# Will this change to a Trainium2 kernel pass its check?

The kernel runs 3 model parts in a row (ditl, santa, persimmon) on the 8 cores of one Trainium2 chip. It is written with Tile and Bass and kept as a source tree under src/, which a build step joins into one file. The check builds it, runs it in the instruction-level simulator with the race detector on, and compares the outputs with a reference. The source before the change passes.

## The change

~~~diff
--- a/src/common/env.py
+++ b/src/common/env.py
@@ -3,7 +3,7 @@
 class Env:
     def __init__(self, tc, ins, outs, arena):
         self.tc, self.nc, self.ins, self.outs, self.arena = tc, tc.nc, ins, outs, arena
-        self.sems = [[tc.alloc_semaphore(f"{e}{i}") for e in ENGINES] for i in range(2)]
+        self.sems = [[tc.alloc_semaphore(f"{e}{i}") for e in ENGINES] for i in range(3)]
         self.settled = tc.alloc_semaphore("settled")
         self.stream = self.consts = self.pid = None
         self.later = []
--- a/src/common/exchange.py
+++ b/src/common/exchange.py
@@ -20,21 +20,24 @@
     with env.tc.tile_critical(name="settle", done={(env.settled, 1): [source[:]]}):
         pool.clobber_nop([pool.lower_ap(source[:])])
         pool.nop().then_inc(env.settled, 1)
-def to_core_0(env, cc, slot, dst, src, whole, sends=1):
+def to_core_0(env, cc, *sends):
     for arm in env.tc.SwitchCoreId([mybir.EngineType.Pool], n=128):
         rank = arm.logical % CORES
         peers = [get_cc_xor_peer_info(arm.logical - rank + r, r, node_id_4=arm.node_id_4) for r in range(CORES)]
         to = peers[rank]
-        cc.remote_dma(dst[rank], src, remote_sem=cc.sems[slot], pid=to.peer_pid, routing_id=to.peer_routing_id, dma_engine_mask=to.peer_dma_mask)
-        if rank == 0 and sends:
-            cc.wait_inc(cc.sems[slot], sends * sum(p.peer_dma_mask.bit_count() for p in peers), acquire=whole if isinstance(whole, list) else [whole])
+        for slot, dst, src, whole in sends:
+            cc.remote_dma(dst[rank], src, remote_sem=cc.sems[slot], pid=to.peer_pid, routing_id=to.peer_routing_id, dma_engine_mask=to.peer_dma_mask)
+            if rank == 0:
+                cc.wait_inc(cc.sems[slot], sum(p.peer_dma_mask.bit_count() for p in peers), acquire=[whole])
 def from_core_7(env, cc, slot, dst, src):
     for arm in env.tc.SwitchCoreId([mybir.EngineType.Pool], n=128):
         rank = arm.logical % CORES
         peers = [get_cc_xor_peer_info(arm.logical - rank + 7, 7 ^ r, node_id_4=arm.node_id_4) for r in range(CORES)]
+        far = peers[0].peer_dma_mask
         for r, to in enumerate(peers if rank == 7 else ()):
-            cc.remote_dma(dst, src(r), remote_sem=cc.sems[slot], pid=to.peer_pid, routing_id=to.peer_routing_id, dma_engine_mask=to.peer_dma_mask)
-        cc.wait_inc(cc.sems[slot], peers[rank].peer_dma_mask.bit_count(), acquire=[dst])
+            mask = far if to.peer_dma_mask == far else to.peer_dma_mask ^ far
+            cc.remote_dma(dst, src(r), remote_sem=cc.sems[slot], pid=to.peer_pid, routing_id=to.peer_routing_id, dma_engine_mask=mask)
+        cc.wait_inc(cc.sems[slot], far.bit_count(), acquire=[dst])
 @contextmanager
 def on_core_0(env):
     with env.tc.If(env.pid == 0):
--- a/src/ditl/layer.py
+++ b/src/ditl/layer.py
@@ -72,7 +72,7 @@
     ffn.down(env, m)
 def finish(env, cc, slot):
     m = env.ditl
-    exchange.to_core_0(env, cc, slot, [env.y0_all[r] for r in range(8)], m.y[:], env.y0_all[:, :, :])
+    exchange.to_core_0(env, cc, (slot, [env.y0_all[r] for r in range(8)], m.y[:], env.y0_all[:, :, :]))
 def store(env, part):
     run, cols = ((0, slice(0, 512)), (0, slice(512, 1024)), (2, slice(0, 512)), (2, slice(512, 1024)), (1, slice(0, 1024)), (3, slice(0, 1024)))[part]
     p, n, rows = tokens.all_rows(env.outs[0])[run]
--- a/src/persimmon/layer.py
+++ b/src/persimmon/layer.py
@@ -30,6 +30,7 @@
     return lambda s, t: proj.run(env, env.persimmon, s) if t == 0 else None
 def rotate(env):
     turns.run(env, env.persimmon)
+def base(env):
     out.base(env, env.persimmon)
 def score(env):
     placed = []
@@ -49,16 +50,15 @@
     softmax.spread(env, env.persimmon)
     def step(s, t):
         m = env.persimmon
-        values.sums(env, m, s) if t == 0 else values.part(env, m, s, t - 1)
+        for f in ((values.sums, values.first), (values.rest,), (values.mixes,))[t]:
+            f(env, m, s)
     return step
-def weigh_rest(env):
-    values.finish(env, env.persimmon)
 def mix(env, cc, slot):
     exchange.gather(cc, slot, env.persimmon.mixes[:], env.persimmon.mix[:], "R p k t -> S p R k t")
-def output(env, cc, slot):
+def output(env, slot):
     m = env.persimmon
     out.run(env, m)
-    exchange.to_core_0(env, cc, slot, [m.ys[:, r, :] for r in range(8)], m.y[:], m.ys[:])
+    return slot, [m.ys[:, r, :] for r in range(8)], m.y[:], m.ys[:]
 def finish(env):
     with exchange.on_core_0(env):
         env.nc.sync.dma_start(out=env.outs[2][:, :], in_=env.persimmon.ys[:].rearrange("p r f -> p (r f)"))
--- a/src/persimmon/values.py
+++ b/src/persimmon/values.py
@@ -1,5 +1,3 @@
-from src.common import warm
-from src.common.section import section
 from src.common.types import ADD, BF16, MUL
 def sums(env, m, s):
     nc, c, a = env.nc, env.consts, env.arena
@@ -17,8 +15,7 @@
     by_head = lambda ap: ap.rearrange("p (h b) -> p b h", h=4)
     by_pair = lambda ap: ap.rearrange("p (b h) -> p b h", h=4)
     s.dve.up(nc.vector.tensor_tensor(out=by_pair(m.vp[:]), in0=by_head(turned), in1=by_pair(m.vp[:]), op=MUL))
-    s.free(s.pe, m.v, m.px, c.ident, c.ones)
-    s.free(s.dve, m.rec, m.vp, *a.banks(0, 2))
+    s.free(s.pe, m.v, c.ident, c.ones)
 def part(env, m, s, j):
     nc, o, v = env.nc, env.arena.bank(1), env.stream.get(f"c_v{j}")
     for g in range(8 * j, 8 * j + 8):
@@ -27,29 +24,28 @@
             last = nc.tensor.matmul(o[:, 16 * g : 16 * g + 16], v[:, g % 8, i * 128 : (i + 1) * 128], rhs, start=i == 0, stop=i == 3)
     s.pe.up(last)
     s.free(s.pe, v, m.px, env.arena.psum[1])
-def finish(env, m):
-    nc, c, a = env.nc, env.consts, env.arena
-    o, out = a.bank(1), a.bank(3)[:, 0:96]
-    half = lambda i: slice(64 * i, 64 * i + 64)
-    with section(env, "c_values", 1) as s:
-        warm.one(env, 2)
-        part(env, m, s, 2)
-        nc.vector.wait_ge(s.pe.sem, s.pe.n)
-        for i in range(2):
-            src = o[half(i), 0:384].rearrange("p (g k n) -> p g k n", k=2, n=8)[:, :, i, :]
-            s.dve.up(nc.vector.tensor_tensor(out=m.u[half(i)].rearrange("p (g n) -> p g n", n=8), in0=src, in1=m.rec[half(i)].rearrange("p (g n) -> p g n", n=8), op=MUL))
-        nc.vector.wait_ge(s.dve.sem, s.dve.n)
-        n = s.dve.up(nc.vector.tensor_tensor(out=m.u[0:64], in0=m.u[0:64], in1=m.vp[:], op=ADD))
-        for _ in range(3):
-            warm.one(env, 2)
-        nc.tensor.wait_ge(s.dve.sem, n)
-        for pair in range(2):
-            for h in range(2):
-                at = 2 * pair + h
-                last = nc.tensor.matmul(out[half(h), 48 * pair : 48 * pair + 48], c.stack[:], m.u[:, at:192:4], start=True, stop=True)
-        nc.scalar.wait_ge(s.pe.sem, s.pe.up(last))
-        s.act.up(nc.scalar.copy(m.mix[:].rearrange("p r b -> p (r b)"), out))
-        s.free(s.pe, m.u, c.ones, c.blocks, c.stack, *a.banks(2))
-        s.free(s.dve, m.rec, m.vp, m.u, *a.banks(0))
-        s.free(s.act, m.mix, *a.banks(2))
+def first(env, m, s):
+    part(env, m, s, 0)
+def rest(env, m, s):
+    nc, o = env.nc, env.arena.bank(1)
+    for j in (1, 2):
+        part(env, m, s, j)
+    nc.vector.wait_ge(s.pe.sem, s.pe.n)
+    for rows in (slice(0, 64), slice(64, 128)):
+        src = o[rows, 0:384].rearrange("p (g k n) -> p g k n", k=2, n=8)[:, :, rows.start // 64, :]
+        s.dve.up(nc.vector.tensor_tensor(out=m.u[rows].rearrange("p (g n) -> p g n", n=8), in0=src, in1=m.rec[rows].rearrange("p (g n) -> p g n", n=8), op=MUL))
+    nc.vector.wait_ge(s.dve.sem, s.dve.n)
+    s.dve.up(nc.vector.tensor_tensor(out=m.u[0:64], in0=m.u[0:64], in1=m.vp[:], op=ADD))
+    s.free(s.dve, m.rec, m.vp, *env.arena.banks(0))
+def mixes(env, m, s):
+    nc, c, out = env.nc, env.consts, env.arena.bank(3)[:, 0:96]
+    nc.tensor.wait_ge(s.dve.sem, s.dve.n)
+    for pair in range(2):
+        for h in range(2):
+            at = 2 * pair + h
+            last = nc.tensor.matmul(out[64 * h : 64 * h + 64, 48 * pair : 48 * pair + 48], c.stack[:], m.u[:, at:192:4], start=True, stop=True)
+    nc.scalar.wait_ge(s.pe.sem, s.pe.up(last))
+    s.act.up(nc.scalar.copy(m.mix[:].rearrange("p r b -> p (r b)"), out))
+    s.free(s.pe, m.u, c.stack)
+    s.free(s.act, m.mix, *env.arena.banks(2))
 
--- a/src/persimmon/weights.py
+++ b/src/persimmon/weights.py
@@ -5,10 +5,10 @@
 def values(env, js):
     w = env.ins["persimmon_v_past"].rearrange("b h s d -> (b h s d)").rearrange("(g p f) -> p g f", p=128, f=512)
     for j in js:
-        env.stream.load(f"c_v{j}", [128, 8, 512], lambda t, j=j: [(t[:], w[:, 8 * j : 8 * j + 8, :])], slot=8 + j)
+        env.stream.load(f"c_v{j}", [128, 8, 512], lambda t, j=j: [(t[:], w[:, 8 * j : 8 * j + 8, :])], slot=(8, 0, 1)[j])
 def projection(env, i):
     n = "qkv"[i]
     env.stream.load(f"c_w{n}", [128, 16, 256], lambda t: [(t[:], env.ins[f"persimmon_w_{n}"].rearrange("(p k) c -> p k c", k=16))], slot=9 + i)
 def out(env):
-    env.stream.load("c_o", [128, 16, 256], lambda t: [(t[:], env.ins["persimmon_w_o"].rearrange("(k p) c -> p k c", p=128))], slot=11)
+    env.stream.load("c_o", [128, 16, 256], lambda t: [(t[:], env.ins["persimmon_w_o"].rearrange("(k p) c -> p k c", p=128))], slot=2)
 
--- a/src/santa/ffn.py
+++ b/src/santa/ffn.py
@@ -9,14 +9,15 @@
     return m.h2s1a[:, :, FIRST.index(k), :] if k in FIRST else m.h2s1b[:, :, SECOND.index(k), :]
 def tokens(m, g):
     return (m.h2s1a, m.h2s1b) if g else (m.h2s0,)
+def weights(env, n, k):
+    return env.stream.get(f"b_up{n // 2}")[:, k, n % 2 * 128 : n % 2 * 128 + 128]
 def up_first(env, m, bias):
     nc, a = env.nc, env.arena
-    ws = [env.stream.get(f"b_up{j}") for j in range(4)]
     with section(env, "b_up1", 0) as s:
         for ks in (FIRST, SECOND):
             for n in range(4):
                 for k in ks:
-                    last = nc.tensor.matmul(a.bank(4 + n)[:, 0:384], ws[k // 4][:, k % 4, n * 128 : (n + 1) * 128], moving(m, 1, k), start=k == FIRST[0], stop=k == SECOND[-1])
+                    last = nc.tensor.matmul(a.bank(4 + n)[:, 0:384], weights(env, n, k), moving(m, 1, k), start=k == FIRST[0], stop=k == SECOND[-1])
                 if ks is SECOND:
                     nc.scalar.wait_ge(s.pe.sem, s.pe.up(last))
                     s.act.up(gelu(env, m, s, 1, n, a.bank(4 + n), bias))
@@ -24,20 +25,19 @@
                     if n % 2:
                         s.free(s.act, getattr(m, f"hid1{n // 2}"))
         env.stream.go(nc.tensor)
-        s.free(s.pe, m.h2s1a, m.h2s1b, *ws)
+        s.free(s.pe, m.h2s1a, m.h2s1b, *(env.stream.get(f"b_up{j}") for j in range(2)))
         s.free(s.act, m.cols)
 def gelu(env, m, s, g, n, bank, bias):
     out = getattr(m, f"hid{g}{n // 2}")[:, n % 2, :].rearrange("p (t s i) -> p s t i", t=3, s=8)
     return env.nc.scalar.activation(out, bank[:, 0:384].rearrange("p (s t i) -> p s t i", s=8, t=3), ACT.Gelu_apprx_tanh, bias=m.cols[:, bias + n : bias + n + 1])
 def up(env, m, g, part, bias, between=None):
     nc, a = env.nc, env.arena
-    ws = [env.stream.get(f"b_up{j}") for j in range(4)]
     with section(env, f"b_up{g}{part}", part % 2) as s:
         groups = Groups(env, s, (4, 5))
         for n in (2 * part, 2 * part + 1):
             def matmuls(bank):
                 for k in range(cfg.KT):
-                    last = nc.tensor.matmul(bank[:, 0:384], ws[k // 4][:, k % 4, n * 128 : (n + 1) * 128], moving(m, g, k), start=k == 0, stop=k == cfg.KT - 1)
+                    last = nc.tensor.matmul(bank[:, 0:384], weights(env, n, k), moving(m, g, k), start=k == 0, stop=k == cfg.KT - 1)
                 return last
             groups.run(matmuls, (nc.scalar, s.act, lambda bank: [gelu(env, m, s, g, n, bank, bias)]))
             s.free(s.act, a.psum[4 + n % 2])
@@ -46,7 +46,7 @@
         if g == 0 and part == 3:
             nc.scalar.preload_act_table(ACT.Exp)
         env.stream.go(nc.tensor)
-        s.free(s.pe, *tokens(m, g), *ws)
+        s.free(s.pe, *tokens(m, g), env.stream.get(f"b_up{part}"))
         s.free(s.act, getattr(m, f"hid{g}{part}"), m.cols)
 def down(env, m, g, nb, i, between=None):
     nc, a, hids = env.nc, env.arena, [getattr(m, f"hid{g}{i}") for i in range(4)]
@@ -60,12 +60,13 @@
                     last = nc.tensor.matmul(bank, hids[k // 2][:, k % 2, t * 128 : (t + 1) * 128], ws[k // 2][:, k % 2, nb * 512 : (nb + 1) * 512], start=k == 0, stop=k == cfg.HID - 1)
                 return last
             groups.run(matmuls, (nc.scalar, s.act, lambda bank: [nc.scalar.copy(part[:, t, :], bank)]))
+            s.free(s.act, a.psum[groups.banks[t % 2]])
+            out = s.act.n
             if between:
                 between(s, t)
-            s.free(s.act, a.psum[groups.banks[t % 2]])
         env.stream.go(nc.tensor)
         s.free(s.pe, *hids, *ws)
-        s.free(s.act, part)
+        s.free(s.act, part, at=out)
     return part
 def add_up(env, m, g, nbs, which, b, stats=None, go=False):
     nc, a, pair = env.nc, env.arena, nbs[0] % 2
--- a/src/santa/layer.py
+++ b/src/santa/layer.py
@@ -37,7 +37,8 @@
         env.stream.behind(m.xt0, m.kv)
         weights.up(env, range(4))
         persimmon_weights.keys(env, (0,))
-        warm.up(env, 16, 3)
+        persimmon.turn_keys(env, range(4, 12), 0)
+        warm.up(env, 2, 3, 1)
         qkv.later(env, m)
         attention.run(env, m, out.Products(env, m, 1, (1, 3)))
         for i in range(4):
@@ -63,7 +64,7 @@
         env.stream.behind(m.h21a, m.h21b)
         weights.down(env, (0, 1))
         persimmon.coefficients(env)
-        persimmon.turn_keys(env, range(12), 0)
+        persimmon.turn_keys(env, range(4), 0)
         out.add_bias(env, m, 1, 6, hold_pool=True)
         for i in range(4):
             give(cc, 0, m, 0, i)
@@ -91,12 +92,9 @@
         then(env)
     exchange.scatter(cc, slot, getattr(m, f"z{nb}")[:], part[:], "R (S i) t f -> S (R i) t f", i=16)
     env.stream.sent(part)
-def add_up(env, cc, slot, g, nbs, which, b, later=None, go=False, wait=True, before=()):
-    waits = [*before, *nbs]
-    for i, (nb, y) in enumerate(zip(nbs, ffn.add_up(env, env.santa, g, nbs, which, b, env.persimmon.work if g else None, go))):
-        n = len(waits) if wait and i == len(nbs) - 1 else 0
-        send = lambda cc, nb=nb, y=y, n=n: exchange.to_core_0(env, cc, slot, [env.y1[g][nb][r] for r in range(8)], y, [env.y1[g][k] for k in waits], n)
-        send(cc) if later is None else later.append(send)
+def add_up(env, slots, g, nbs, which, b, go=False):
+    ys = ffn.add_up(env, env.santa, g, nbs, which, b, env.persimmon.work if g else None, go)
+    return [(slot, [env.y1[g][nb][r] for r in range(8)], y, env.y1[g][nb]) for slot, nb, y in zip(slots, nbs, ys)]
 def store(env, g, nb):
     cols = slice(nb * 512, (nb + 1) * 512)
     with exchange.on_core_0(env):
@@ -112,18 +110,18 @@
         ffn.up(env, m, 0, 0, env.b_up)
         stream.pause()
         ditl.store(env, 4)
-        add_up(env, None, 1, 1, (0, 2), 1, 6, env.later)
+        persimmon.load_values(env, (1,))
+        env.later += add_up(env, (1, 5), 1, (0, 2), 1, 6)
 def block_0(env):
     tc, m, c, stream = env.tc, env.santa, env.persimmon, env.stream
-    with tc.collective(replica_groups=ALL, shared_outs=[c.hs[:], c.xr[:], env.y1[1][:, :, :, :], m.z0[:]], sems=5) as cc:
+    with tc.collective(replica_groups=ALL, shared_outs=[c.hs[:], c.xr[:], env.y1[1][:, :, :, :], m.z0[:]], sems=7) as cc:
         ffn.up(env, m, 0, 1, env.b_up)
         stream.pause()
         ditl.store(env, 5)
-        persimmon.load_values(env, (0,))
-        add_up(env, None, 2, 1, (1, 3), 0, 7, env.later)
+        persimmon.load_values(env, (0, 2))
+        env.later += add_up(env, (2, 6), 1, (1, 3), 0, 7)
         ffn.up(env, m, 0, 2, env.b_up, persimmon.level(env))
-        for send in env.later:
-            send(cc)
+        exchange.to_core_0(env, cc, *env.later)
         stream.pause()
         persimmon.norm(env)
         persimmon.share(env, cc, 0, 4)
@@ -131,30 +129,30 @@
         stream.pause()
         store(env, 1, 0)
         store(env, 1, 2)
+        stream.behind(c.h, m.ya, m.yb)
+        persimmon.load_output(env)
         down(env, cc, 3, 0, 0, 0, persimmon.project(env), persimmon.rotate)
+        persimmon.base(env)
         store(env, 1, 1)
         store(env, 1, 3)
-        persimmon.load_values(env, (1, 2))
     landing = [m.z1[:], m.z2[:], m.z3[:], c.mixes[:], c.ys[:], env.y1[0][:, :, :, :]]
-    with tc.collective(replica_groups=ALL, shared_outs=landing, sems=8) as cc:
+    with tc.collective(replica_groups=ALL, shared_outs=landing, sems=9) as cc:
         down(env, cc, 0, 0, 2, 1, persimmon.score(env))
-        persimmon.load_output(env)
         persimmon.maxima(env)
         down(env, cc, 1, 0, 1, 2, persimmon.exponents(env))
-        down(env, cc, 2, 0, 3, 3, persimmon.weigh(env))
-        persimmon.weigh_rest(env)
+        sends = add_up(env, (4,), 0, (0,), 2, 4)
+        sends += add_up(env, (5,), 0, (2,), 2, 5)
+        down(env, cc, 2, 0, 3, 3, persimmon.weigh(env), lambda env: exchange.to_core_0(env, cc, *sends))
         persimmon.mix(env, cc, 3)
-        add_up(env, cc, 4, 0, (0,), 0, 4, wait=False)
-        add_up(env, cc, 4, 0, (2,), 1, 5, before=(0,))
-        add_up(env, cc, 5, 0, (1,), 0, 4)
-        add_up(env, cc, 6, 0, (3,), 1, 5, go=True)
-        warm.up(env, 5, 3, 0)
-        persimmon.output(env, cc, 7)
         store(env, 0, 0)
         store(env, 0, 2)
-        stream.pause()
+        one = add_up(env, (6,), 0, (1,), 2, 4)
+        warm.up(env, 10, 2, 0)
+        three = add_up(env, (8,), 0, (3,), 1, 5, go=True)
+        last = persimmon.output(env, 7)
+        exchange.to_core_0(env, cc, *one, *three, last)
         store(env, 0, 1)
+        stream.close()
         store(env, 0, 3)
-        stream.close()
         persimmon.finish(env)
 
--- a/src/santa/plan.py
+++ b/src/santa/plan.py
@@ -52,6 +52,6 @@
     **{f"z{i}": ([128, 3, 512], BF16, A + (64 + 3 * i) * KB) for i in range(4)},
     "ya": ([128, 512], BF16, A + 5 * KB),
     "yb": ([128, 512], BF16, A + 6 * KB),
-    **{f"yo{i}": ([128, 512], BF16, SLOTS[i]) for i in range(4)},
+    **{f"yo{i}": ([128, 512], BF16, SLOTS[3] + i * KB) for i in range(4)},
 }
 
--- a/src/santa/weights.py
+++ b/src/santa/weights.py
@@ -7,7 +7,7 @@
     env.stream.load("b_o", [128, 2, 2048], lambda t: [(t[:], tiled(env.ins["santa_w_o"], 0, 2))], slot=7)
 def up(env, js):
     for j in js:
-        env.stream.load(f"b_up{j}", [128, 4, 1024], lambda t, j=j: [(t[:], tiled(env.ins["santa_w_up"], 4 * j, 4))], slot=j)
+        env.stream.load(f"b_up{j}", [128, 16, 256], lambda t, j=j: [(t[:], tiled(env.ins["santa_w_up"], 0, 16, (256 * j, 256 * j + 256)))], slot=j)
 def down(env, js):
     for j in js:
         env.stream.load(f"b_down{j}", [128, 2, 2048], lambda t, j=j: [(t[:], tiled(env.ins["santa_w_down"], 2 * j, 2))], slot=4 + j)
~~~

## Review

Nothing has been read yet beyond the diff, which rewrites add_up, down, block_0 and the yo tiles. This look, taken from the hunk in src/santa/layer.py, is to find out in what order the lines before block_0 load, pause, section and send, and which tiles stay live across them.

~~~text
$ cat -n src/santa/layer.py | sed -n '24,103p'
24	    landing = [m.xs0[:], m.xs1[:], m.kvs[:]] + [getattr(m, f"zo1{n}")[:] for n in range(4)]
25	    with tc.collective(replica_groups=ALL, shared_outs=landing, sems=5) as cc:
26	        warm.up(env, 2, 7)
27	        ln.first(env, m, x)
28	        exchange.gather(cc, 0, m.xs1[:], m.xt1[:], "R p k i -> S p R k i")
29	        env.pack_b.out(env.nc, m.cols[:], "b_q", "b_m")
30	        fold.bias_out(env, m)
31	        qkv.keys_values(env, m)
32	        exchange.settle(env, m.xt1)
33	        exchange.gather(cc, 1, m.kvs[:], m.kv[:], "R p k t -> S p R k t")
34	        exchange.gather(cc, 2, m.xs0[:], m.xt0[:], "R p k i -> S p R k i")
35	        out.load(env, m)
36	        persimmon.load(env)
37	        env.stream.behind(m.xt0, m.kv)
38	        weights.up(env, range(4))
39	        persimmon_weights.keys(env, (0,))
40	        warm.up(env, 16, 3)
41	        qkv.later(env, m)
42	        attention.run(env, m, out.Products(env, m, 1, (1, 3)))
43	        for i in range(4):
44	            give(cc, 3, m, 1, i)
45	    at = {name: env.pack_b.at[name][0] for name in env.pack_b.at}
46	    env.b_up, gains = at["b_up"], (at["g_m"], at["b_m"])
47	    landing = [getattr(m, f"zo0{n}")[:] for n in range(4)] + [m.h2s1a[:], m.h2s1b[:], m.h2s0[:], env.y0_all[:, :, :]]
48	    with tc.collective(replica_groups=ALL, shared_outs=landing, sems=6) as cc:
49	        rest, one, two = out.Products(env, m, 0, (1, 3, 6, 7)), ln.Second(env, m, 1, c.power3), ln.Second(env, m, 0, c.power4)
50	        out.sums(env, m, 1, 0, x, 1)
51	        with section(env, "b_ln2", 0) as s:
52	            out.add(env, m, s, 1, 1, x)
53	            one.spread(s)
54	            turns = iter((2, 2, 2, 0))
55	            one.level(s, lambda: rest.run(s, next(turns), dve=False))
56	            env.nc.tensor.wait_ge(s.dve.sem, s.dve.n)
57	            one.turn(s, gains)
58	            rest.free(s)
59	        exchange.gather(cc, 2, m.h2s1a[:], m.h21a[:], "R p k i -> S p R k i")
60	        exchange.settle(env, m.h21a)
61	        exchange.gather(cc, 5, m.h2s1b[:], m.h21b[:], "R p k i -> S p R k i")
62	        out.products(env, rest, 6, 1)
63	        env.stream.behind(m.h21a, m.h21b)
64	        weights.down(env, (0, 1))
65	        persimmon.coefficients(env)
66	        persimmon.turn_keys(env, range(12), 0)
67	        out.add_bias(env, m, 1, 6, hold_pool=True)
68	        for i in range(4):
69	            give(cc, 0, m, 0, i)
70	        env.stream.behind(*(getattr(m, f"po0{n}") for n in range(4)))
71	        weights.down(env, (2, 3))
72	        ffn.up_first(env, m, env.b_up)
73	        env.stream.pause()
74	        out.sums(env, m, 0, 0, x, 0)
75	        ditl.finish(env, cc, 4)
76	        with section(env, "b_ln2b", 1) as s:
77	            out.add(env, m, s, 0, 1, x)
78	            two.spread(s)
79	        ffn.up(env, m, 1, 2, env.b_up, two.level)
80	        env.stream.pause()
81	        with section(env, "b_ln2c", 1) as s:
82	            two.turn(s, gains)
83	        exchange.gather(cc, 3, m.h2s0[:], m.h20[:], "R p k i -> S p R k i")
84	        ffn.up(env, m, 1, 3, env.b_up)
85	        env.stream.pause()
86	        out.add_bias(env, m, 0, 4)
87	def down(env, cc, slot, g, nb, i, between=None, then=None):
88	    m = env.santa
89	    part = ffn.down(env, m, g, nb, i, between)
90	    if then:
91	        then(env)
92	    exchange.scatter(cc, slot, getattr(m, f"z{nb}")[:], part[:], "R (S i) t f -> S (R i) t f", i=16)
93	    env.stream.sent(part)
94	def add_up(env, cc, slot, g, nbs, which, b, later=None, go=False, wait=True, before=()):
95	    waits = [*before, *nbs]
96	    for i, (nb, y) in enumerate(zip(nbs, ffn.add_up(env, env.santa, g, nbs, which, b, env.persimmon.work if g else None, go))):
97	        n = len(waits) if wait and i == len(nbs) - 1 else 0
98	        send = lambda cc, nb=nb, y=y, n=n: exchange.to_core_0(env, cc, slot, [env.y1[g][nb][r] for r in range(8)], y, [env.y1[g][k] for k in waits], n)
99	        send(cc) if later is None else later.append(send)
100	def store(env, g, nb):
101	    cols = slice(nb * 512, (nb + 1) * 512)
102	    with exchange.on_core_0(env):
103	        env.nc.sync.dma_start(out=env.outs[1][384 * g : 384 * g + 384, cols].rearrange("(r i) f -> r i f", i=48), in_=env.y1[g][nb])
~~~

The lines gave the order: weights.up at 38, turn_keys at 66, ffn.up_first at 72, scatter then stream.sent at 92 and 93. They do not show where y tiles are written or which banks serve. From add_up at line 96, this look asks which tiles, banks and frees src/santa/ffn.py uses, and how its down section ends.

~~~text
$ cat -n src/santa/ffn.py | sed -n '34,100p'
34	    ws = [env.stream.get(f"b_up{j}") for j in range(4)]
35	    with section(env, f"b_up{g}{part}", part % 2) as s:
36	        groups = Groups(env, s, (4, 5))
37	        for n in (2 * part, 2 * part + 1):
38	            def matmuls(bank):
39	                for k in range(cfg.KT):
40	                    last = nc.tensor.matmul(bank[:, 0:384], ws[k // 4][:, k % 4, n * 128 : (n + 1) * 128], moving(m, g, k), start=k == 0, stop=k == cfg.KT - 1)
41	                return last
42	            groups.run(matmuls, (nc.scalar, s.act, lambda bank: [gelu(env, m, s, g, n, bank, bias)]))
43	            s.free(s.act, a.psum[4 + n % 2])
44	            if between and n % 2 == 0:
45	                between(s)
46	        if g == 0 and part == 3:
47	            nc.scalar.preload_act_table(ACT.Exp)
48	        env.stream.go(nc.tensor)
49	        s.free(s.pe, *tokens(m, g), *ws)
50	        s.free(s.act, getattr(m, f"hid{g}{part}"), m.cols)
51	def down(env, m, g, nb, i, between=None):
52	    nc, a, hids = env.nc, env.arena, [getattr(m, f"hid{g}{i}") for i in range(4)]
53	    part = getattr(m, f"part{g}{nb % (4, 3)[g]}")
54	    ws = [env.stream.get(f"b_down{j}") for j in range(4)]
55	    with section(env, f"b_down{g}{nb}", i % 2) as s:
56	        groups = Groups(env, s, (6, 7) if i % 2 == 0 else (7, 6))
57	        for t in range(3):
58	            def matmuls(bank):
59	                for k in range(cfg.HID):
60	                    last = nc.tensor.matmul(bank, hids[k // 2][:, k % 2, t * 128 : (t + 1) * 128], ws[k // 2][:, k % 2, nb * 512 : (nb + 1) * 512], start=k == 0, stop=k == cfg.HID - 1)
61	                return last
62	            groups.run(matmuls, (nc.scalar, s.act, lambda bank: [nc.scalar.copy(part[:, t, :], bank)]))
63	            if between:
64	                between(s, t)
65	            s.free(s.act, a.psum[groups.banks[t % 2]])
66	        env.stream.go(nc.tensor)
67	        s.free(s.pe, *hids, *ws)
68	        s.free(s.act, part)
69	    return part
70	def add_up(env, m, g, nbs, which, b, stats=None, go=False):
71	    nc, a, pair = env.nc, env.arena, nbs[0] % 2
72	    fold, ps, cols = env.consts.fold[:].rearrange("p t f -> p (t f)"), a.bank(b), slice(512 * pair, 512 * pair + 512)
73	    zs, y, x1 = [getattr(m, f"z{nb}") for nb in nbs], (m.ya, m.yb)[pair] if g else getattr(m, f"yo{nbs[0]}"), (m.x10, m.x11)[g]
74	    rows = slice(0, 128) if len(nbs) == 2 else slice(64 * (nbs[0] // 2), 64 * (nbs[0] // 2) + 64)
75	    with section(env, f"b_sum{g}{nbs[0]}", which) as s:
76	        if len(nbs) == 2:
77	            nc.tensor.matmul(ps, m.zeros[:], env.consts.blocks[0:1].rearrange("p b f -> p (b f)"), start=True, stop=False, skip_group_check=True)
78	        for t in range(3):
79	            f = fold[:, 48 * t : min(48 * t + 64, 144)]
80	            for nb, z in zip(nbs, zs):
81	                at = 64 * (nb // 2)
82	                last = nc.tensor.matmul(ps[at : at + f.shape[1]], f, z[:, t, :], start=t == 0 and len(nbs) == 1, stop=t == 2, skip_group_check=True)
83	        if go:
84	            env.stream.go(nc.tensor)
85	        nc.vector.wait_ge(s.pe.sem, s.pe.up(last))
86	        n = s.dve.up(nc.vector.tensor_tensor(out=y[rows], in0=ps[rows], in1=x1[rows, cols], op=ADD))
87	        s.free(s.dve, *a.banks(b))
88	        if stats is not None:
89	            nc.vector.wait_ge(s.dve.sem, n)
90	            s.dve.up(nc.vector.bn_stats(out=stats[rows, 6 * pair : 6 * pair + 6], in_=y[rows]))
91	            s.free(s.dve, stats)
92	        s.free(s.pe, *zs, env.consts.fold, *((m.zeros, env.consts.blocks) if len(nbs) == 2 else ()))
93	        s.free(s.dve, y, x1)
94	    return [y[64 * (nb // 2) : 64 * (nb // 2) + 48] for nb in nbs]
~~~

Lines 51 to 94 showed down on banks 6 and 7, add_up on bank b and section index which, and z freed through s.pe at 92. They do not show what that index selects. From section at lines 55 and 75, this look asks how src/common/section.py clears its semaphores, orders frees, and takes the argument at.

~~~text
$ cat -n src/common/section.py | sed -n '1,60p'
1	from contextlib import contextmanager
2	ENGINES = ("pe", "act", "dve", "pool", "sp")
3	class Count:
4	    def __init__(self, sem):
5	        self.sem, self.n = sem, 0
6	    def up(self, inst, by=1):
7	        inst.then_inc(self.sem, by)
8	        self.n += by
9	        return self.n
10	class Section:
11	    def __init__(self, sems, done):
12	        self.done = done
13	        for name, sem in zip(ENGINES, sems):
14	            setattr(self, name, Count(sem))
15	    def free(self, count, *tensors, at=None):
16	        self.done.setdefault((count.sem, count.n if at is None else at), []).extend(t[:] for t in tensors)
17	@contextmanager
18	def section(env, name, which=0):
19	    done = {}
20	    s = Section(env.sems[which], done)
21	    with env.tc.tile_critical(name=name, done=done):
22	        yield s
23	        for e in ENGINES:
24	            c = getattr(s, e)
25	            if c.n:
26	                done.setdefault((c.sem, c.n), [])
~~~

Section maps index to env.sems[which] and restarts its counts at zero, and at sets an earlier release count. Those lines do not show when a hardware semaphore is cleared between sections of one index. From env.stream.load and go in the diff, this look asks where the stream methods and the tile_critical callers are defined.

~~~text
$ grep -rnE 'def (load|get|go|pause|behind|sent|close|give|__init__)\b|SLOTS\b|tile_critical|env\.sems|to_core_0|load_values|turn_keys' src
src/ditl/layer.py:75:    exchange.to_core_0(env, cc, slot, [env.y0_all[r] for r in range(8)], m.y[:], env.y0_all[:, :, :])
src/ditl/mod.py:5:def load(env, m):
src/ditl/qkv.py:5:def load(env, m):
src/ditl/qkv.py:44:    def __init__(self, env, m, s, g):
src/ditl/pipeline.py:4:    def __init__(self, scores, maxima, turn, shift, keys, weigh, norm, after=None):
src/ditl/pipeline.py:8:    def __init__(self, env, s, scale):
src/common/bias.py:1:def load(eng, rows, vectors):
src/common/section.py:4:    def __init__(self, sem):
src/common/section.py:11:    def __init__(self, sems, done):
src/common/section.py:20:    s = Section(env.sems[which], done)
src/common/section.py:21:    with env.tc.tile_critical(name=name, done=done):
src/common/arena.py:5:    def __init__(self, nc, stack):
src/common/groups.py:2:    def __init__(self, env, s, banks):
src/common/stream.py:3:SLOTS = 12
src/common/stream.py:7:    def __init__(self, env):
src/common/stream.py:9:        self.sems = [env.tc.alloc_semaphore(f"slot{i}") for i in range(SLOTS + 3)]
src/common/stream.py:12:    def behind(self, *sources):
src/common/stream.py:14:        with self.env.tc.tile_critical(name="behind", done={(self.paused, 1): [t[:] for t in sources]}):
src/common/stream.py:17:    def sent(self, source):
src/common/stream.py:20:    def pause(self):
src/common/stream.py:22:        with self.env.tc.tile_critical(name="pause", done={(self.paused, 1): []}):
src/common/stream.py:25:    def close(self):
src/common/stream.py:27:    def go(self, engine):
src/common/stream.py:29:    def load(self, name, shape, srcs, slot):
src/common/stream.py:30:        at = RING + slot * SLOT if slot < SLOTS else CACHE + (slot - SLOTS) * SLOT
src/common/stream.py:33:        with self.env.tc.tile_critical(name=f"load_{name}", done=done):
src/common/stream.py:39:    def get(self, name):
src/common/columns.py:3:    def __init__(self, rows):
src/common/columns.py:5:    def load(self, eng, name, vector):
src/common/env.py:4:    def __init__(self, tc, ins, outs, arena):
src/common/exchange.py:20:    with env.tc.tile_critical(name="settle", done={(env.settled, 1): [source[:]]}):
src/common/exchange.py:23:def to_core_0(env, cc, slot, dst, src, whole, sends=1):
src/santa/layer.py:8:def load(env):
src/santa/layer.py:18:def give(cc, slot, m, g, i):
src/santa/layer.py:66:        persimmon.turn_keys(env, range(12), 0)
src/santa/layer.py:98:        send = lambda cc, nb=nb, y=y, n=n: exchange.to_core_0(env, cc, slot, [env.y1[g][nb][r] for r in range(8)], y, [env.y1[g][k] for k in waits], n)
src/santa/layer.py:122:        persimmon.load_values(env, (0,))
src/santa/layer.py:137:        persimmon.load_values(env, (1, 2))
src/santa/plan.py:4:SLOTS = [A + (100 + 8 * i) * KB for i in range(12)]
src/santa/plan.py:36:    **{f"po1{i}": ([128, 3, 512], BF16, SLOTS[5 + i // 2] + i % 2 * 3 * KB) for i in range(4)},
(56 lines in all)
~~~

The grep located the stream methods at src/common/stream.py lines 7 to 39, and the slot table at src/santa/plan.py line 4. The diff moves c_v1, c_v2 and c_o to slots 0, 1 and 2. This look asks what makes a load wait for an earlier tile in its slot, and what go, pause, behind and close do.

~~~text
$ cat -n src/common/stream.py | sed -n '1,45p'
1	from src.common.types import BF16, KB
2	SLOT = 8 * KB
3	SLOTS = 12
4	RING = 104 * KB
5	CACHE = 80 * KB
6	class Stream:
7	    def __init__(self, env):
8	        self.env, self.loads = env, {}
9	        self.sems = [env.tc.alloc_semaphore(f"slot{i}") for i in range(SLOTS + 3)]
10	        self.gate, self.held = env.tc.alloc_semaphore("gate"), 0
11	        self.paused = env.tc.alloc_semaphore("paused")
12	    def behind(self, *sources):
13	        sp = self.env.nc.sync
14	        with self.env.tc.tile_critical(name="behind", done={(self.paused, 1): [t[:] for t in sources]}):
15	            sp.clobber_nop([sp.lower_ap(t[:]) for t in sources])
16	            sp.nop().then_inc(self.paused, 1)
17	    def sent(self, source):
18	        self.held += 1
19	        self.behind(source)
20	    def pause(self):
21	        self.held += 1
22	        with self.env.tc.tile_critical(name="pause", done={(self.paused, 1): []}):
23	            self.env.nc.sync.wait_ge(self.gate, self.held)
24	            self.env.nc.sync.nop().then_inc(self.paused, 1)
25	    def close(self):
26	        self.behind(*{t.name: t for t in self.loads.values()}.values())
27	    def go(self, engine):
28	        engine.nop().then_inc(self.gate, 1)
29	    def load(self, name, shape, srcs, slot):
30	        at = RING + slot * SLOT if slot < SLOTS else CACHE + (slot - SLOTS) * SLOT
31	        t = self.env.arena.place(f"w_{name}", shape, BF16, at)
32	        parts, done, sem = srcs(t), {}, self.sems[slot]
33	        with self.env.tc.tile_critical(name=f"load_{name}", done=done):
34	            for view, src in parts:
35	                self.env.nc.sync.dma_start(out=view, in_=src).then_inc(sem, 16)
36	            done[(sem, 16 * len(parts))] = [t[:]]
37	        self.loads[name] = t
38	        return t
39	    def get(self, name):
40	        return self.loads[name]
~~~

Lines 29 to 38 show a load placed, for slots below 12, at RING plus 8 KB times slot, with no wait of its own written there; lines 20 to 24 show pause waiting for gate to reach held. They do not show the neighbours in those bytes. From SLOTS and yo in the diff, this look asks which santa tiles lie in slots 0 to 3 and 8.

~~~text
$ cat -n src/santa/plan.py | sed -n '1,58p'
1	from src.common.types import BF16, F32, KB
2	A = 4 * KB
3	T = A + 196 * KB
4	SLOTS = [A + (100 + 8 * i) * KB for i in range(12)]
5	TABLE = {
6	    "wf": ([128, 8, 512], BF16, A + 44 * KB),
7	    "ga": ([128, 2, 2, 8], BF16, A + 58 * KB + 512),
8	    "ga32": ([128, 2, 2, 8], F32, A + 58 * KB + 576),
9	    "fold": ([128, 2, 256], F32, A + 59 * KB),
10	    "rows": ([44, 128], BF16, A + 43 * KB),
11	    "cols": ([128, 44], F32, T + 6688),
12	    "bias": ([128, 4], F32, T + 6880),
13	    "work": ([128, 64], F32, A + 8 * KB),
14	    "brow": ([128, 1024], BF16, A),
15	    "xn": ([128, 1024], BF16, A + 6 * KB),
16	    **{f"xt{g}": ([128, 8, 48], BF16, A + 40 * KB + 768 * g) for g in range(2)},
17	    "xs0": ([128, 8, 8, 48], BF16, A + 12 * KB),
18	    "xs1": ([128, 8, 8, 48], BF16, A + 18 * KB),
19	    "kv": ([128, 2, 96], BF16, A + 42 * KB),
20	    "kvs": ([128, 8, 2, 96], BF16, A + 64 * KB),
21	    "q": ([128, 2, 768], BF16, A + 28 * KB),
22	    "kt": ([128, 768], BF16, A + 31 * KB),
23	    "vt": ([128, 768], BF16, A + 32 * KB + 512),
24	    "v": ([128, 6, 128], BF16, A + 34 * KB),
25	    "p": ([128, 3, 768], BF16, A + 18 * KB),
26	    "pt": ([128, 2, 768], BF16, A + 24 * KB),
27	    "mixq": ([128, 2, 128], BF16, A + 52 * KB),
28	    "nm": ([128, 12], F32, A + 52 * KB + 512),
29	    "sums": ([128, 12], F32, A + 52 * KB + 576),
30	    "rec": ([128, 12], F32, A + 52 * KB + 640),
31	    "mix0": ([128, 2, 384], BF16, A + 3 * KB + 512),
32	    "mix1": ([128, 2, 384], BF16, A + 2 * KB),
33	    "pairs32": ([128, 128], F32, A + 27 * KB),
34	    "pairs16": ([128, 128], BF16, A + 27 * KB + 512),
35	    "zeros": ([1, 128], BF16, A + 27 * KB + 768),
36	    **{f"po1{i}": ([128, 3, 512], BF16, SLOTS[5 + i // 2] + i % 2 * 3 * KB) for i in range(4)},
37	    **{f"po0{i}": ([128, 3, 512], BF16, A + (18, 21, 28, 31)[i] * KB) for i in range(4)},
38	    **{f"zo{g}{i}": ([128, 3, 512], BF16, SLOTS[8 + 2 * g + i // 2] + i % 2 * 3 * KB) for g in range(2) for i in range(4)},
39	    "x11": ([128, 1024], F32, A + 12 * KB),
40	    "x10": ([128, 1024], F32, A + 16 * KB),
41	    "xn21": ([128, 1024], BF16, A + 36 * KB),
42	    "xn20": ([128, 1024], BF16, A + 2 * KB),
43	    "h21a": ([128, 10, 48], BF16, A + 24 * KB),
44	    "h21b": ([128, 6, 48], BF16, A + 24 * KB + 960),
45	    "h20": ([128, 16, 48], BF16, A + 25 * KB + 512),
46	    "h2s1a": ([128, 8, 10, 48], BF16, A + 40 * KB),
47	    "h2s1b": ([128, 8, 6, 48], BF16, A + 47 * KB + 512),
48	    "h2s0": ([128, 8, 16, 48], BF16, A + 52 * KB),
49	    **{f"hid{g}{i}": ([128, 2, 384], BF16, A + (28 + 6 * g) * KB + 1536 * i) for g in range(2) for i in range(4)},
50	    **{f"part1{i}": ([128, 3, 512], BF16, (A + 20 * KB, SLOTS[11], SLOTS[11] + 3 * KB)[i]) for i in range(3)},
51	    **{f"part0{i}": ([128, 3, 512], BF16, A + (52 + 3 * i) * KB) for i in range(4)},
52	    **{f"z{i}": ([128, 3, 512], BF16, A + (64 + 3 * i) * KB) for i in range(4)},
53	    "ya": ([128, 512], BF16, A + 5 * KB),
54	    "yb": ([128, 512], BF16, A + 6 * KB),
55	    **{f"yo{i}": ([128, 512], BF16, SLOTS[i]) for i in range(4)},
56	}
~~~

The diff moves the yo tiles from slots 0 to 3 into slot 3, and the table puts no other santa tile in slots 0 to 3. Open hazards: persimmon tiles in slots 0 to 3 or 8, banks 1 to 5, turned keys beside attention tiles, engine masks in from_core_7, section index 2. From slot=8+j, this look asks where persimmon's tiles and loads lie.

~~~text
$ grep -rnE 'KB|slot=|def |turn_keys|section\(|SLOTS' src/persimmon
src/persimmon/proj.py:3:def run(env, m, s):
src/persimmon/layer.py:4:def load(env):
src/persimmon/layer.py:7:def coefficients(env):
src/persimmon/layer.py:12:def turn_keys(env, ns, which):
src/persimmon/layer.py:14:def load_projection(env, i):
src/persimmon/layer.py:16:def load_values(env, js):
src/persimmon/layer.py:18:def load_output(env):
src/persimmon/layer.py:20:def level(env):
src/persimmon/layer.py:23:def norm(env):
src/persimmon/layer.py:25:def share(env, cc, slot, slot2):
src/persimmon/layer.py:29:def project(env):
src/persimmon/layer.py:31:def rotate(env):
src/persimmon/layer.py:34:def score(env):
src/persimmon/layer.py:36:    def step(s, t):
src/persimmon/layer.py:44:def maxima(env):
src/persimmon/layer.py:46:def exponents(env):
src/persimmon/layer.py:48:def weigh(env):
src/persimmon/layer.py:50:    def step(s, t):
src/persimmon/layer.py:54:def weigh_rest(env):
src/persimmon/layer.py:56:def mix(env, cc, slot):
src/persimmon/layer.py:58:def output(env, cc, slot):
src/persimmon/layer.py:62:def finish(env):
src/persimmon/values.py:4:def sums(env, m, s):
src/persimmon/values.py:22:def part(env, m, s, j):
src/persimmon/values.py:30:def finish(env, m):
src/persimmon/values.py:34:    with section(env, "c_values", 1) as s:
src/persimmon/plan.py:1:from src.common.types import BF16, F32, KB
src/persimmon/plan.py:2:A = 4 * KB
src/persimmon/plan.py:3:T = A + 196 * KB
src/persimmon/plan.py:5:    "xn": ([128, 1024], BF16, A + 34 * KB),
src/persimmon/plan.py:6:    "h": ([128, 16, 48], BF16, A + 38 * KB),
src/persimmon/plan.py:7:    "hs": ([128, 16, 48], BF16, A + 40 * KB),
src/persimmon/plan.py:10:    "qd": ([48, 4, 2, 64], BF16, A + 3 * KB),
src/persimmon/plan.py:11:    "v": ([48, 4, 64], BF16, A + 39 * KB + 512),
src/persimmon/plan.py:12:    "rot": ([48, 2, 4, 64], F32, A + 26 * KB),
src/persimmon/plan.py:13:    "t2": ([48, 2, 4, 64], F32, A + 10 * KB),
src/persimmon/plan.py:14:    "sel": ([128, 192, 8], F32, A + 40 * KB),
src/persimmon/plan.py:15:    "px": ([128, 24, 9, 8], BF16, A + 46 * KB),
src/persimmon/plan.py:16:    "rec": ([128, 192], F32, A + 50 * KB),
src/persimmon/plan.py:17:    "u": ([128, 192], BF16, A + 51 * KB),
(80 lines in all)
~~~

The lines put c.h at A plus 38 KB, px, rec and u at A plus 46 to 51 KB, outside the slots, but stopped at src/persimmon/plan.py line 17, so the turned keys, ys, mixes and any tile in slots are unseen. From that table, this look asks where the remaining persimmon tiles lie.

~~~text
$ cat -n src/persimmon/plan.py | sed -n '4,60p'
4	TABLE = {
5	    "xn": ([128, 1024], BF16, A + 34 * KB),
6	    "h": ([128, 16, 48], BF16, A + 38 * KB),
7	    "hs": ([128, 16, 48], BF16, A + 40 * KB),
8	    "t": ([128, 768], F32, A),
9	    "qkv": ([48, 2, 4, 64], F32, A),
10	    "qd": ([48, 4, 2, 64], BF16, A + 3 * KB),
11	    "v": ([48, 4, 64], BF16, A + 39 * KB + 512),
12	    "rot": ([48, 2, 4, 64], F32, A + 26 * KB),
13	    "t2": ([48, 2, 4, 64], F32, A + 10 * KB),
14	    "sel": ([128, 192, 8], F32, A + 40 * KB),
15	    "px": ([128, 24, 9, 8], BF16, A + 46 * KB),
16	    "rec": ([128, 192], F32, A + 50 * KB),
17	    "u": ([128, 192], BF16, A + 51 * KB),
18	    "vp": ([64, 192], F32, A + 34 * KB),
19	    "mixes": ([128, 8, 2, 48], BF16, A + 36 * KB + 512),
20	    "ys": ([48, 8, 256], BF16, A + 20 * KB),
21	    "bias": ([48, 3, 256], BF16, T),
22	    "base": ([48, 256], F32, T + 1536),
23	    "xr": ([48, 256], BF16, T + 2560),
24	    "bo": ([48, 256], BF16, T + 3072),
25	    "y": ([48, 256], BF16, T + 2560),
26	    "qm": ([128, 24, 2, 8], BF16, T + 4096),
27	    "s9": ([128, 24, 9], F32, T + 4864),
28	    "p9": ([128, 24, 9], BF16, T + 5728),
29	    "e9": ([128, 24, 9], F32, A + 34 * KB + 768),
30	    "small": ([128, 4, 32], F32, A + 35 * KB + 608),
31	    "mix": ([128, 2, 48], BF16, A + 9 * KB + 256),
32	    "gb": ([128, 2, 16], BF16, A + 9 * KB + 448),
33	    "gains": ([48, 2, 64], BF16, A + 9 * KB + 512),
34	    "angle": ([48, 2, 16], BF16, A + 9 * KB + 768),
35	    "cf": ([48, 2, 64], F32, T + 3584),
36	    "sf": ([48, 2, 32], F32, A + 8 * KB + 512),
37	    "work": ([128, 32], F32, A + 8 * KB + 768),
38	    "power": ([128, 2], F32, T + 6912 + 160),
39	    "ss": ([48, 24], F32, A + 9 * KB),
40	    "newc": ([48, 2, 4, 16], F32, T + 6176),
41	}
~~~

The table puts no persimmon tile in the twelve slots; y reuses xr at T plus 2560, so base must precede output, as the diff keeps. It shows no tile for turned keys. From turn_keys, tiled, warm.up, banks and get_cc_xor_peer_info in the diff, this look asks where keys load, what tiled accepts, and how banks are grouped.

~~~text
$ grep -rnE 'c_k|[a-z_]*weights\.(keys|values|projection|out)\(|def (tiled|up|one|bank|banks|place|turn|keys)\b|tiled\(|self\.psum|return .*psum|get_cc_xor|out=a?rena|persimmon\.turn_keys|m\.base|c\.base' src
src/ditl/layer.py:49:        weights.out(env)
src/ditl/attention.py:24:    def turn(t):
src/ditl/weights.py:7:        env.stream.load(f"a_{name}{j}", [128, 4, 1024], lambda t, j=j: [(t[:], tiled(env.ins[f"ditl_w_{name}"], 4 * j, 4))], slot=slots[j])
src/ditl/weights.py:12:def up(env, js):
src/ditl/weights.py:15:        env.stream.load(f"a_up{j}", [128, 8, 512], lambda t, part=part: [(t[:], tiled(env.ins["ditl_w_up"], 0, 8, part))], slot=(10, 11, 0, 1, 2, 3, 4, 5)[j])
src/ditl/ffn.py:8:def up(env, m):
src/ditl/pipeline.py:27:    def turn(self, unit, k):
src/common/norm.py:47:def turn(nc, s, banks, cols, ident, ready):
src/common/warm.py:2:def one(env, bank):
src/common/warm.py:11:def up(env, n, bank, which=0):
src/common/section.py:6:    def up(self, inst, by=1):
src/common/arena.py:11:        self.psum = [pairs[0], pairs[0], pairs[1], pairs[1], *(nc.alloc_psum_tensor(f"bank{i}", [P, 1, BANK], F32) for i in range(4, 8))]
src/common/arena.py:12:    def place(self, name, shape, dtype, at):
src/common/arena.py:23:    def bank(self, i, n=1):
src/common/arena.py:24:        return self.psum[i][:, :, :] if n == 2 else self.psum[i][:, i % 2 if i < 4 else 0, :]
src/common/arena.py:25:    def banks(self, *which):
src/common/arena.py:26:        return list({id(self.psum[i]): self.psum[i] for i in which}.values())
src/common/columns.py:10:    def turn(self, nc, bank, ident):
src/common/weights.py:1:def tiled(w, first, n, cols=None):
src/common/exchange.py:3:from concourse.replica_groups import get_cc_xor_peer_info
src/common/exchange.py:26:        peers = [get_cc_xor_peer_info(arm.logical - rank + r, r, node_id_4=arm.node_id_4) for r in range(CORES)]
src/common/exchange.py:34:        peers = [get_cc_xor_peer_info(arm.logical - rank + 7, 7 ^ r, node_id_4=arm.node_id_4) for r in range(CORES)]
src/santa/layer.py:16:    weights.out(env)
src/santa/layer.py:17:    persimmon_weights.keys(env, (1, 2))
src/santa/layer.py:39:        persimmon_weights.keys(env, (0,))
src/santa/layer.py:66:        persimmon.turn_keys(env, range(12), 0)
src/santa/ln.py:39:    def turn(self, s, cols):
src/santa/attention.py:27:    def turn(self, i):
src/santa/weights.py:7:    env.stream.load("b_o", [128, 2, 2048], lambda t: [(t[:], tiled(env.ins["santa_w_o"], 0, 2))], slot=7)
src/santa/weights.py:8:def up(env, js):
src/santa/weights.py:10:        env.stream.load(f"b_up{j}", [128, 4, 1024], lambda t, j=j: [(t[:], tiled(env.ins["santa_w_up"], 4 * j, 4))], slot=j)
src/santa/weights.py:13:        env.stream.load(f"b_down{j}", [128, 2, 2048], lambda t, j=j: [(t[:], tiled(env.ins["santa_w_down"], 2 * j, 2))], slot=4 + j)
src/santa/ffn.py:32:def up(env, m, g, part, bias, between=None):
src/persimmon/layer.py:15:    weights.projection(env, i)
src/persimmon/layer.py:17:    weights.values(env, js)
src/persimmon/layer.py:19:    weights.out(env)
src/persimmon/weights.py:1:def keys(env, js):
src/persimmon/weights.py:4:        env.stream.load(f"c_k{j}", [128, 8, 512], lambda t, j=j: [(t[:], w[:, 8 * j : 8 * j + 8, :])], slot=12 + j)
src/persimmon/scores.py:4:    kr, bank = env.stream.get(f"c_k{j}"), a.bank(j)
src/persimmon/rotate.py:33:def place(env, m, s):
(47 lines in all)
~~~

The result put keys 1 and 2 at line 17 of src/santa/layer.py, before their earlier turn; banks 0 and 1 share one PSUM tensor and 2 and 3 another (src/common/arena.py line 11); tiled takes cols. from_core_7 relies on get_cc_xor_peer_info, imported in src/common/exchange.py line 3: where does the library compute peer_dma_mask?

~~~text
$ grep -rnE 'peer_dma_mask|def get_cc_xor_peer_info|DMA_MASK|_dma_mask\b.*=|dma_engine_mask' lib/concourse
(library or docs, not printed)
~~~

The grep pointed to lib/concourse/replica_groups.py, with the field at line 536 and get_cc_xor_peer_info at line 551. The mask values themselves did not show. The count far.bit_count() holds for each receiver just if each chosen mask has that many engines; this look asks what mask the function returns for each exclusive-or distance.

~~~text
$ cat -n lib/concourse/replica_groups.py | sed -n '528,602p'
(library or docs, not printed)
~~~

The function returns a CCPeerInfo whose mask comes from get_dma_mask_from_physical; the mask for each distance was not shown, so equal counts stay open. Another open hazard is turn_keys moving ahead of coefficients (line 65 of src/santa/layer.py). This look asks what the key turn reads, where it writes, and its banks.

~~~text
$ grep -rnE 'turn_keys|coefficients|transpose|turned|c_k|\bkr\b|in range\(4|for n in|ident|keys\.|a\.bank\(|\bns\b' src/persimmon
src/persimmon/proj.py:5:    wq, wk, wv = (env.stream.get(f"c_w{n}") for n in "qkv")
src/persimmon/proj.py:6:    q, k, v = a.bank(2)[0:48, 0:256], a.bank(2)[0:48, 256:512], a.bank(3)[64:112, 0:256]
src/persimmon/proj.py:17:    dst, both = m.qkv[:].rearrange("p i h d -> p (i h d)"), a.bank(2)[0:48, :]
src/persimmon/layer.py:7:def coefficients(env):
src/persimmon/layer.py:10:    prepare.coefficients(env, env.persimmon)
src/persimmon/layer.py:12:def turn_keys(env, ns, which):
src/persimmon/layer.py:13:    keys.turn(env, env.persimmon, ns, which)
src/persimmon/values.py:6:    ps, turned = a.bank(0), a.bank(2).bitcast(BF16)[0:64, 0:192]
src/persimmon/values.py:7:    for h in range(4):
src/persimmon/values.py:8:        nc.tensor.transpose(turned[:, 48 * h : 48 * h + 48], m.v[:, h, :], c.ident[0:48, 0:48])
src/persimmon/values.py:19:    s.dve.up(nc.vector.tensor_tensor(out=by_pair(m.vp[:]), in0=by_head(turned), in1=by_pair(m.vp[:]), op=MUL))
src/persimmon/values.py:20:    s.free(s.pe, m.v, m.px, c.ident, c.ones)
src/persimmon/values.py:23:    nc, o, v = env.nc, env.arena.bank(1), env.stream.get(f"c_v{j}")
src/persimmon/values.py:25:        for i in range(4):
src/persimmon/values.py:32:    o, out = a.bank(1), a.bank(3)[:, 0:96]
src/persimmon/ln.py:8:    norm.level(nc, s, m.xn[:], [part[:] for part in x], m.work, 2, cfg.EPS, c.minus_half, m.power, pairs, env.arena.bank(1))
src/persimmon/ln.py:15:        ps = a.bank(0).bitcast(BF16)[:, 0 : 16 * 48]
src/persimmon/ln.py:19:                last = nc.tensor.transpose(ps[lo : lo + 64, k * 48 : (k + 1) * 48], m.xn[rows, k:1024:16], c.ident[rows, rows])
src/persimmon/ln.py:26:        s.free(s.pe, m.xn, c.ident)
src/persimmon/weights.py:4:        env.stream.load(f"c_k{j}", [128, 8, 512], lambda t, j=j: [(t[:], w[:, 8 * j : 8 * j + 8, :])], slot=12 + j)
src/persimmon/scores.py:4:    kr, bank = env.stream.get(f"c_k{j}"), a.bank(j)
src/persimmon/scores.py:6:        for k in range(4):
src/persimmon/scores.py:8:            last = nc.tensor.matmul(bank[:, at : at + 16], kr[:, g, k * 128 : (k + 1) * 128], m.qm[:, 8 * j + g].rearrange("p k n -> p (k n)"), start=True, stop=True)
src/persimmon/scores.py:10:    s.free(s.pe, kr)
src/persimmon/prepare.py:15:def coefficients(env, m):
src/persimmon/rotate.py:35:    t, ps = a.bank(0).bitcast(BF16)[:, 0:192].rearrange("p (h b) -> p h b", h=4), a.bank(2)[:, 0:24]
src/persimmon/rotate.py:36:    for h in range(4):
src/persimmon/rotate.py:37:        last = nc.tensor.transpose(t[:, h, :], m.qd[:, h].rearrange("p a d -> p (a d)"), c.ident[0:48, 0:48])
src/persimmon/rotate.py:47:    s.free(s.pe, m.qd, m.newc, c.ident, c.pairs)
src/persimmon/softmax.py:6:    near, turned, best, back = (m.small[:, i, :] for i in range(4))
src/persimmon/softmax.py:11:        dve(s, nc.vector.transpose(turned, near))
src/persimmon/softmax.py:12:        dve(s, nc.vector.tensor_reduce(out=best[:, 0:2], in_=turned.rearrange("p (n s) -> p n s", n=2), axis=AX, op=MAX))
src/persimmon/softmax.py:13:        dve(s, nc.vector.tensor_copy(turned.rearrange("p (n s) -> p n s", n=2), best[:, 0:2].unsqueeze(2).broadcast_to([128, 2, 16])))
src/persimmon/softmax.py:14:        dve(s, nc.vector.transpose(back, turned))
src/persimmon/out.py:8:    ps = a.bank(0)[0:48, 0:256]
src/persimmon/keys.py:4:def turn(env, m, ns, which, banks=(6, 7, 4, 5)):
src/persimmon/keys.py:6:    with section(env, "c_keys", which) as s:
src/persimmon/keys.py:8:        for n in ns:
src/persimmon/keys.py:9:            kr = env.stream.get(f"c_k{n // 4}")
src/persimmon/keys.py:10:            pair = kr[:, 2 * (n % 4) : 2 * (n % 4) + 2, :]
(44 lines in all)
~~~

The key turn works in section c_keys on banks 6, 7, 4 and 5 and takes c_k{n // 4} (src/persimmon/keys.py lines 4 to 10); where it writes, its waits, and whether it needs coefficients were not shown. That stays open, as does the cross-half engine count. What does the check return for the changed kernel?

## Verdict

1. The change moves c_v1, c_v2 and c_o to slots 0 to 2, packs yo into slot 3, splits b_up by columns, and moves two of the yo sums and eight of the twelve key-turn indices earlier.
2. Slots: the new b_up pairs columns n // 2, so up(part) reads and frees b_up{part}. c_v1 follows up(0,0), c_v2 follows up(0,1), c_o follows up(0,2). Both plan tables put just yo in slots 0 to 3. The four yo tiles take 1 KB each. Closed, except that the call of up(0,3) before yo was not printed.
3. Values: pair 0 is freed by rest after DVE. Pair 1 is freed by ACT after PE, which waited for DVE. Closed.
4. Sends: each send now has its own slot and count, within 7 and 9 semaphores. Closed.
5. down: at=out is the count of the last ACT copy of part, before mixes adds more. Closed.
6. Gate: the last go has no pause left; earlier pauses keep their counts. src/common/stream.py lines 20 to 28 show no wait above that. Closed.
7. Section index 2 repeats consecutively, as index 1 did before for b_down03 and c_values; the clearing rule in Tile was not read. Open, likely harmless.
8. from_core_7 needs the mask chosen for each receiver to hold as many engines as far. Open and weightiest, likely true.
9. The key turn from n = 4 and its independence of coefficients are open, likely sound. The kernel likely passes.

Forecast: passes.

## The check

~~~text
tile_stack_ditl_santa_persimmon.py: 50 modules, 2052 lines
Relative error of output 0 in the simulator: 2.409e-03
Relative error of output 1 in the simulator: 4.862e-03
Relative error of output 2 in the simulator: 5.117e-03
1 passed
~~~

## What the pass rests on

The changed kernel passed with relative errors of 2.4e-03, 4.9e-03 and 5.1e-03, so the open mask and key-turn hazards did not fire. The heaviest choice left is yo in slot 3 while c_v1, c_v2 and c_o hold slots 0 to 2. This look asks how src/common/arena.py places a tile over an older one.

~~~text
$ cat -n src/common/arena.py | sed -n '1,45p'
1	from src.common.types import F32, KB, P
2	SLAB = 207 * KB
3	BANK = 512
4	class Arena:
5	    def __init__(self, nc, stack):
6	        self.nc = nc
7	        self.base = -(-nc.sbuf_base // 32) * 32
8	        self.slab = stack.enter_context(nc.sbuf_tensor("slab", [P, SLAB // 4], F32))
9	        assert nc.sbuf_base == self.base + SLAB
10	        pairs = [nc.alloc_psum_tensor(f"pair{i}", [P, 2, BANK], F32) for i in range(2)]
11	        self.psum = [pairs[0], pairs[0], pairs[1], pairs[1], *(nc.alloc_psum_tensor(f"bank{i}", [P, 1, BANK], F32) for i in range(4, 8))]
12	    def place(self, name, shape, dtype, at):
13	        size = 4 if dtype == F32 else 2
14	        for d in shape[1:]:
15	            size *= d
16	        assert at % 32 == 0 and at + size <= SLAB, (name, at, size)
17	        return self.nc.alloc_sbuf_tensor_at(name, list(shape), dtype, offset=self.base + at)
18	    def table(self, layer, rows):
19	        out = Table()
20	        for name, (shape, dtype, at) in rows.items():
21	            setattr(out, name, self.place(f"{layer}_{name}", shape, dtype, at))
22	        return out
23	    def bank(self, i, n=1):
24	        return self.psum[i][:, :, :] if n == 2 else self.psum[i][:, i % 2 if i < 4 else 0, :]
25	    def banks(self, *which):
26	        return list({id(self.psum[i]): self.psum[i] for i in which}.values())
27	class Table:
28	    pass
~~~

The SBUF tiles are placed by plain offset (lines 12 to 22), and no check against a live neighbour is written there, so the offset of yo decides whether it overlaps c_o before output reads it. The check on a read's last writer is expected to report a loss. This look asks where the library raises that message.

~~~text
$ grep -rnE 'potentially conflicting|uninitialized (read|memory|data)|[Uu]ninitialized.*(SBUF|PSUM|tensor)' lib/concourse
(nothing)
~~~

The arena lines leave the output projection as the reader of c_o in question, and the earlier grep named src/persimmon/out.py line 8 with bank 0. This look asks which engine reads c_o there, over which of its sixteen k rows, and whether any wait on the yo writes stands before that read.

~~~text
$ cat -n src/persimmon/out.py | sed -n '1,40p'
1	from src.common.section import section
2	from src.common.types import ADD
3	from src.persimmon import config as cfg
4	def base(env, m):
5	    env.nc.gpsimd.tensor_tensor(out=m.base[:], in0=m.xr[:], in1=m.bo[:], op=ADD)
6	def run(env, m):
7	    nc, a, w = env.nc, env.arena, env.stream.get("c_o")
8	    ps = a.bank(0)[0:48, 0:256]
9	    with section(env, "c_out") as s:
10	        for k in range(cfg.KT):
11	            last = nc.tensor.matmul(ps, m.mixes[:, k // 2, k % 2, :], w[:, k, :], start=k == 0, stop=k == cfg.KT - 1)
12	        nc.vector.wait_ge(s.pe.sem, s.pe.up(last))
13	        s.dve.up(nc.vector.tensor_tensor(out=m.y[:], in0=ps, in1=m.base[:], op=ADD))
14	        s.free(s.pe, m.mixes, w, *a.banks(0))
15	        s.free(s.dve, m.y, m.base, *a.banks(0))
~~~

The library grep printed nothing for those words, so the raising lines stay unseen. src/persimmon/out.py lines 7 to 11 read all 16 k rows of c_o on PE, with no reload after the yo writes. With yo moved to slot 2, over bytes of c_o, what does the check report?

The offset SLOTS[3] keeps the four yo tiles off c_o, which now sits in slot 2 from block_0 until the output projection. With SLOTS[2] the four yo tiles lie on the first 4 KB of each partition of c_o, and the DVE additions of add_up write 64 rows of each, after its load and before the PE matmuls of src/persimmon/out.py line 11. The program issues those writes after the load and before the read, and Tile orders accesses to overlapping `alloc_sbuf_tensor_at` placements under different names like accesses to one tensor, so no cycle or race is expected. The PE read should instead find bytes last written through yo, not through w_c_o: a bad read.

~~~diff
--- a/src/santa/plan.py
+++ b/src/santa/plan.py
@@ -52,6 +52,6 @@
     **{f"z{i}": ([128, 3, 512], BF16, A + (64 + 3 * i) * KB) for i in range(4)},
     "ya": ([128, 512], BF16, A + 5 * KB),
     "yb": ([128, 512], BF16, A + 6 * KB),
-    **{f"yo{i}": ([128, 512], BF16, SLOTS[3] + i * KB) for i in range(4)},
+    **{f"yo{i}": ([128, 512], BF16, SLOTS[2] + i * KB) for i in range(4)},
 }
 
~~~

The build succeeds, then the run fails with a bad read: the PE matmul on w_c_o in c_out reports bytes that are uninitialized or potentially conflicting with a yo tile. No deadlock and no race is named.

~~~text
tile_stack_ditl_santa_persimmon.py: 50 modules, 2052 lines
E   concourse.bass_interp.WorkerFailure: Worker process crashed during simulation: 3 (exit code 1), 4 (exit code 1), 5 (exit code 1), 6 (exit code 1), 7 (exit code 1), 8 (exit code 1)
E   Worker 3 raised RuntimeError: Attempt to read data for sbuf tensor timed_kernel/w_c_o_5161 (id: 234) accessed memory that's potentially conflicting with
E     - timed_kernel/b_yo0_1414 (debug: Some(OpDebugInfo(OpDebugInfoData { op_name: None, tensorizer_id: None, filename: Some("tile_stack_ditl_santa_persimmon.py"), lineno: Some(36), bass_funcname: Some("common_arena__Arena.place"), kernel_name: Some("test_tile_stack_ditl_santa_persimmon:timed_kernel"), 
E    [len(self.mem_ids) = 234]
E   caused by RuntimeError: in instruction I-6067: OpDebugInfo(OpDebugInfoData { op_name: None, tensorizer_id: None, filename: Some("tile_stack_ditl_santa_persimmon.py"), lineno: Some(1095), bass_funcname: Some("persimmon_out__run"), kernel_name: Some("test_tile_stack_ditl_santa_persimmon:timed_kernel"), 
E   (The other workers' errors are in this exception's `raised`, and on stderr.)
1 failed
~~~

## Why

The change loads c_o into slot 2 (src/persimmon/weights.py) and places the four yo tiles in slot 3, at SLOTS[3] + i * KB (src/santa/plan.py), so they share no bytes. The PE matmuls at src/persimmon/out.py line 11 read all 16 k rows of w_c_o, and in program order they follow the add_up calls that write yo. With yo at SLOTS[2] instead, worker 3 raised an error in persimmon_out__run: its read of w_c_o was potentially conflicting with b_yo0. That run isolates the offset of yo against c_o. It does not isolate the slots of c_v1 and c_v2, the masks in from_core_7, the earlier key turn or section index 2. The kernel held with yo apart from c_o, and failed when add_up wrote yo on bytes of c_o before the matmuls of c_out read them.

Read before the verdict: src/santa/layer.py:24-103, src/santa/ffn.py:34-100, src/common/section.py:1-60, src/common/stream.py:1-45, src/santa/plan.py:1-58, src/persimmon/plan.py:4-60, lib/concourse/replica_groups.py:528-602.
